# Will this change to a Trainium2 kernel pass its check?

The kernel runs 3 model parts in a row (falcon, hunyuan, whisper) on the 8 cores of one Trainium2 chip. It is written with Tile and Bass and kept as a source tree under src/, which a build step joins into one file. The check builds it, runs it in the instruction-level simulator with the race detector on, and compares the outputs with a reference. The source before the change passes.

## The change

~~~diff
--- a/src/common/ffn.py
+++ b/src/common/ffn.py
@@ -25,6 +25,7 @@
         for r in range(8):
             nc.tensor.matmul(ps[rows, 128 * j:128 * j + 128], recv[:, r, j, :], env.consts.ident[:],
                              start=False, stop=j == count - 1 and r == 7)
+        yield pe_us(8 * 128)
     return ps[rows, :]
 def total_few(env, recv, bias, n, span, banks):
     nc, count = env.nc, recv.shape[2]
@@ -93,8 +94,8 @@
         for j in range(0, count, 4):
             k = min(4, count - j)
             c = slice(128 * (m0 + j), 128 * (m0 + j + k))
-            close(total(env, recv[:, :, j:j + k, :], self.bias[:, c], rows, sum_banks[(j // 4) % len(sum_banks)]), c)
-            yield pe_us(8 * k * 128)
+            ps = yield from total(env, recv[:, :, j:j + k, :], self.bias[:, c], rows, sum_banks[(j // 4) % len(sum_banks)])
+            close(ps, c)
 def until_sent(gen):
     for us in gen:
         if us == SENT:
--- a/src/hunyuan/self_attn.py
+++ b/src/hunyuan/self_attn.py
@@ -20,7 +20,7 @@
             for c in range(2):
                 nc.tensor.matmul(ps[:, c, 0:HALF], q[:, head, 128 * i:128 * i + 128], k[:, head, HALF * c:HALF * c + HALF], start=True, stop=True)
             nc.vector.reduce_max(low[:, i:i + 1], ps[:, :, 0:HALF], axis=AX.XY)
-            env.filler.warm(0.27)
+            env.fill(0.5)
             yield 0.4
         split_max(env, low[:], self.pad[head], M_ROW)
     def max_rows(self, head, turn_bank):
--- a/src/hunyuan/stages.py
+++ b/src/hunyuan/stages.py
@@ -75,7 +75,6 @@
         att.max_rows(1, 6)
         close(0)
         run(att.head(1, (0, 2), (4, 5)))
-        env.fill(0.5)
         close(1)
         env.filler.finish()
         flat, mix_t = mix[:].rearrange("p r h e -> p (r h e)"), env.tile("h_mixt", [128, KD, OWN], BF, self.map.exps[1].start)
~~~

## Review

The change makes total in src/common/ffn.py a generator, swaps a warm for env.fill(0.5) in src/hunyuan/self_attn.py, and drops one fill in src/hunyuan/stages.py. Question: how is total defined in src/common/ffn.py, and which PSUM bank does it use?

~~~text
$ cat -n src/common/ffn.py | sed -n '1,80p'
1	from contextlib import nullcontext
2	from src.common.order import pe_us
3	from src.common.types import ACTF, BF, F32
4	from src.common.vectors import add_row
5	SENT = 0.0
6	PAUSE = 1e3
7	def up(env, weight, kd, h, cores, m, hid, bias, bank):
8	    nc, t = env.nc, h.shape[3]
9	    n = cores.stop - cores.start
10	    ps = env.bank("up_ps", [128, n, t], F32, bank)
11	    for k in range(kd):
12	        nc.tensor.matmul(ps[:], weight(k), h[:, cores, k, :], start=k == 0, stop=k == kd - 1)
13	    last = nc.scalar.activation(hid[:, m, :], ps[:].rearrange("p r t -> p (r t)"), ACTF.Gelu_apprx_tanh, bias=bias)
14	    return pe_us(kd * n * t), last
15	def down(env, weight, mh, hid, bank):
16	    ps = env.bank("dn_ps", [128, hid.shape[2]], F32, bank)
17	    for m in range(mh):
18	        env.nc.tensor.matmul(ps[:], weight(m), hid[:, m, :], start=m == 0, stop=m == mh - 1)
19	    return ps
20	def total(env, recv, bias, rows, bank):
21	    nc, count, n = env.nc, recv.shape[2], rows.stop - rows.start
22	    ps = env.bank("sum_ps", [128, 128 * count], F32, bank)
23	    add_row(env, ps[rows, :], bias, n)
24	    for j in range(count):
25	        for r in range(8):
26	            nc.tensor.matmul(ps[rows, 128 * j:128 * j + 128], recv[:, r, j, :], env.consts.ident[:],
27	                             start=False, stop=j == count - 1 and r == 7)
28	    return ps[rows, :]
29	def total_few(env, recv, bias, n, span, banks):
30	    nc, count = env.nc, recv.shape[2]
31	    ps = env.bank("few_ps", [128, count, n], F32, banks[0])
32	    for r in range(8):
33	        nc.tensor.matmul(ps[:], env.consts.ident[:], recv[:, r, :, :], start=r == 0, stop=r == 7)
34	    sums = env.tile("few_sums", [128, count, n], F32, span)
35	    nc.vector.tensor_copy(sums[:], ps[:])
36	    blocks = []
37	    for i, j0 in enumerate(range(0, count, 4)):
38	        k = min(4, count - j0)
39	        out = env.bank("few_out", [n, 128 * k], F32, banks[i])
40	        add_row(env, out[:], bias[:, 128 * j0:128 * (j0 + k)], n)
41	        for j in range(k):
42	            nc.tensor.matmul(out[:, 128 * j:128 * j + 128], sums[:, j0 + j, :], env.consts.ident32[:], start=False, stop=j == k - 1)
43	        blocks.append(out[:])
44	    return blocks
45	class Sums:
46	    def __init__(self, env, weight, mh, bias, send_at, recv_at):
47	        self.env, self.weight, self.mh, self.bias = env, weight, mh, bias
48	        self.send_at, self.recv_at, self.n = send_at, recv_at, 0
49	        self.few = None
50	        self.dense = ()
51	    def pipelined(self, pieces, m0, count, send, banks):
52	        env, groups = self.env, [(j, piece) for j in range(count) for piece in pieces]
53	        def steps(i):
54	            j, (hid, _, _) = groups[i]
55	            c = slice(128 * (m0 + j), 128 * (m0 + j) + 128)
56	            return [(self.weight(m, c), hid[:, m, :]) for m in range(self.mh)]
57	        def out(i, ps):
58	            return ps[:, 0:groups[i][1][0].shape[2]]
59	        def evacuate(i, ps):
60	            j, (_, place, view) = groups[i]
61	            return env.evac.copy(place(send, j), view(out(i, ps)), only=engine(i))
62	        def engine(i):
63	            return ("act", "dve")[(i // len(pieces) + i) % 2]
64	        wide = max(hid.shape[2] for hid, _, _ in pieces)
65	        env.pipeline.run("dn_ps", len(groups), [128, wide], banks, steps, evacuate, self.dense, [send], engine, out)
66	    def run(self, pieces, m0, count, rows, close, banks, sum_banks, stream=None, early=False):
67	        env, t, n = self.env, rows.stop - rows.start, 0
68	        send = env.tile("send", [128, 8, count, t], BF, self.send_at[self.n % len(self.send_at)])
69	        recv = env.tile("recv", [128, 8, count, t], BF, self.recv_at[self.n % len(self.recv_at)])
70	        flat = "p r j t -> p r (j t)"
71	        to = recv[:].rearrange(flat)
72	        self.n += 1
73	        with env.exchange.open(to, stream=stream) if early else nullcontext() as ex:
74	            if self.dense:
75	                self.pipelined(pieces, m0, count, send, banks)
76	            for j in range(0 if self.dense else count):
77	                c = slice(128 * (m0 + j), 128 * (m0 + j) + 128)
78	                for hid, place, view in pieces:
79	                    ps = down(env, lambda m: self.weight(m, c), self.mh, hid, banks[n % len(banks)])
80	                    n += 1
~~~

total takes one bank via env.bank and accumulates 8 matmuls per j; with the change it pauses after each j while sum_ps accumulates. The lines shown end before the caller. Question: what does run do around the close call, and what is SENT, PAUSE and until_sent used for?

~~~text
$ cat -n src/common/ffn.py | sed -n '80,150p'
80	                    n += 1
81	                    env.evac.copy(place(send, j), view(ps[:]))
82	                    yield pe_us(self.mh * hid.shape[2])
83	            if early:
84	                ex.all_to_all(send[:].rearrange(flat))
85	        if not early:
86	            env.exchange.all_to_all(to, send[:].rearrange(flat), stream=stream)
87	        yield SENT
88	        if t < 32 and count > 8:
89	            for i, ps in enumerate(total_few(env, recv, self.bias, t, self.few, sum_banks)):
90	                close(ps, slice(128 * (m0 + 4 * i), 128 * (m0 + min(count, 4 * i + 4))))
91	            yield 3.0
92	            return
93	        for j in range(0, count, 4):
94	            k = min(4, count - j)
95	            c = slice(128 * (m0 + j), 128 * (m0 + j + k))
96	            close(total(env, recv[:, :, j:j + k, :], self.bias[:, c], rows, sum_banks[(j // 4) % len(sum_banks)]), c)
97	            yield pe_us(8 * k * 128)
98	def until_sent(gen):
99	    for us in gen:
100	        if us == SENT:
101	            return
102	        yield us
103	def lagged(gens, lag, before_last=None, done=lambda i: None, pause=False):
104	    waiting = []
105	    for i, gen in enumerate(gens):
106	        yield from until_sent(gen)
107	        waiting.append((i, gen))
108	        if len(waiting) > lag:
109	            first, gen = waiting.pop(0)
110	            yield from gen
111	            done(first)
112	    for i, gen in waiting:
113	        if before_last and i == len(gens) - 1:
114	            before_last()
115	        if pause and i == len(gens) - 1:
116	            yield PAUSE
117	        yield from gen
118	        done(i)
~~~

The first lines showed total with a plain return of ps[rows, :]. Question: which lines in src/ call total, until_sent, PAUSE or Sums, so that a caller left on the plain form would show?

~~~text
$ grep -rnE '\btotal\(|import.*total|until_sent|PAUSE|SENT|Sums\(|sum_ps|\.total\b' src
src/hunyuan/close.py:2:from src.common.ffn import until_sent
src/hunyuan/close.py:46:        run(until_sent(down))
src/hunyuan/ffn.py:36:        sums = ffn.Sums(env, lambda m, c: env.stream.take(f"h_wdn{m // 2 * 2}")[:, m % 2, c], MH, bias, send_at, recv_at)
src/whisper/ffn.py:33:    ps = env.bank("w_sum_ps", [T, SLICE], F32, banks[0])
src/common/vectors.py:7:        self.total = sum(self.counts)
src/common/vectors.py:8:        assert self.total <= 128
src/common/vectors.py:9:        self.raw = env.tile(name + "_raw", [self.total, 128], BF, temp)
src/common/vectors.py:18:        out = self.tile = env.tile(self.name + "_col", [128, self.total], F32, span)
src/common/vectors.py:19:        ps = env.bank(self.name + "_ps", [128, self.total], BF, bank)
src/common/vectors.py:20:        nc.tensor.transpose(ps[:], self.raw[:], env.consts.ident[0:self.total, 0:self.total])
src/common/ffn.py:5:SENT = 0.0
src/common/ffn.py:6:PAUSE = 1e3
src/common/ffn.py:20:def total(env, recv, bias, rows, bank):
src/common/ffn.py:22:    ps = env.bank("sum_ps", [128, 128 * count], F32, bank)
src/common/ffn.py:87:        yield SENT
src/common/ffn.py:96:            close(total(env, recv[:, :, j:j + k, :], self.bias[:, c], rows, sum_banks[(j // 4) % len(sum_banks)]), c)
src/common/ffn.py:98:def until_sent(gen):
src/common/ffn.py:100:        if us == SENT:
src/common/ffn.py:106:        yield from until_sent(gen)
src/common/ffn.py:116:            yield PAUSE
src/falcon/ffn.py:2:from src.common.ffn import lagged, until_sent
src/falcon/ffn.py:24:        self.sums = ffn.Sums(env, lambda m, c: env.stream.take(f"f_wdn{m // 2 * 2}")[:, m % 2, c], MH, b_down, send_at, recv_at)
src/falcon/ffn.py:47:            yield from until_sent(gen)
~~~

Line 96 of src/common/ffn.py calls total, and the grep showed no other caller; Sums is built in src/hunyuan/ffn.py line 36 and src/falcon/ffn.py line 24. Question: what does the falcon side hand to run, and with what lag?

~~~text
$ cat -n src/falcon/ffn.py | sed -n '1,80p'
1	from src.common import ffn
2	from src.common.ffn import lagged, until_sent
3	from src.common.owners import OWN2, REST
4	from src.common.types import ACTF, ALU
5	from src.falcon.config import KD, MH, NEXT_M, PIECE
6	FIRST = ((0, 3), (3, 3), (6, 3), (9, 2))
7	LATER = ((NEXT_M, 3), (NEXT_M + 3, 2))
8	SLOT, SENDS, RECVS = 3 * OWN2 * 8 * 2, 4, 4
9	def up(env, cols, h, hid_tile, first, banks):
10	    weights = [env.stream.take(f"f_wup{k}") for k in range(0, KD, 4)]
11	    tile, bias = cols
12	    hid = hid_tile[:, :, first:first + 8 * PIECE]
13	    def steps(m):
14	        return [(weights[k // 4][:, k % 4, 128 * m:128 * m + 128], h[:, :, k, :]) for k in range(KD)]
15	    def gelu(m, ps):
16	        return env.nc.scalar.activation(hid[:, m, :], ps[:].rearrange("p r t -> p (r t)"), ACTF.Gelu_apprx_tanh, bias=bias[:, m:m + 1])
17	    env.pipeline.run("f_up_ps", MH, [128, 8, PIECE], banks, steps, gelu, [h, *weights], [hid_tile, tile])
18	def piece(hid, at, q):
19	    return (hid, lambda send, j: send[:, :, j, at:at + PIECE * q].rearrange("p r (q t) -> p q r t", q=q),
20	            lambda ps: ps.rearrange("p (q r t) -> p q r t", q=q, t=PIECE))
21	class Down:
22	    def __init__(self, env, b_down, x1, y, hid_x, hid_y, hid_b, send_at, recv_at):
23	        self.env, self.x1, self.y = env, x1, y
24	        self.sums = ffn.Sums(env, lambda m, c: env.stream.take(f"f_wdn{m // 2 * 2}")[:, m % 2, c], MH, b_down, send_at, recv_at)
25	        self.reads = [hid_x, hid_y] + [env.stream.take(f"f_wdn{m}") for m in range(0, MH, 2)]
26	        self.next, self.rest = [piece(hid_x, 0, 2), piece(hid_y, 2 * PIECE, 1)], [piece(hid_b, 0, 1)]
27	    def run(self, pieces, m0, count, rows, *how, early=False):
28	        def close(ps, c):
29	            self.env.nc.vector.tensor_tensor(self.y[rows, c], ps, self.x1[rows, c], ALU.add)
30	        return self.sums.run(pieces, m0, count, rows, close, *how, early=early)
31	    def first(self, *how):
32	        self.sums.dense = self.reads
33	        gens = [self.run(self.next, m0, count, slice(0, OWN2), *how, early=True) for m0, count in FIRST]
34	        def before_last():
35	            self.sums.dense = ()
36	            self.env.fill(7.0)
37	        yield from lagged(gens, 2, before_last)
38	    def later(self, *how):
39	        gens = [self.run(self.next, m0, count, slice(0, OWN2), *how) for m0, count in LATER]
40	        gens += [self.run(self.rest, m0, 8, slice(OWN2, OWN2 + REST), *how) for m0 in (0, 8)]
41	        return Later(gens)
42	class Later:
43	    def __init__(self, gens):
44	        self.gens = gens
45	    def products(self):
46	        for gen in self.gens:
47	            yield from until_sent(gen)
48	    def sums(self, which):
49	        for gen in self.gens[which]:
50	            yield from gen
~~~

The falcon lines show down pieces and closes passed through, with the bank lists arriving in *how, not shown yet. The first change touches the falcon and hunyuan paths alike. Question: what do the run and fill helpers and the interleaving of generators in src/common/order.py do at a yield?

~~~text
$ cat -n src/common/order.py | sed -n '1,80p'
1	from collections import deque
2	from concourse import mybir
3	from src.common.types import F32
4	WARM_US, WARM_BANK = 0.133, 7
5	def run(gen):
6	    for _ in gen:
7	        pass
8	def merge(main, other, ahead=0):
9	    gens = [other] * ahead + [main]
10	    for g in gens:
11	        next(g, None)
12	    live = [main, other]
13	    while live:
14	        for g in list(live):
15	            if next(g, live) is live:
16	                live.remove(g)
17	class Fill:
18	    def __init__(self, env):
19	        self.env, self.queue = env, deque()
20	    def add(self, gen):
21	        self.queue.append(gen)
22	    def fill(self, us):
23	        while self.queue and us > 0:
24	            took = next(self.queue[0], None)
25	            if took is None:
26	                self.queue.popleft()
27	            else:
28	                us -= took
29	        self.warm(us)
30	    def warm(self, us):
31	        n = int(us / WARM_US)
32	        if n > 0:
33	            ps, zeros = self.env.bank("warm_ps", [128, 256], F32, WARM_BANK), self.env.consts.idle
34	            for _ in range(n):
35	                self.env.nc.tensor.matmul(ps[:], zeros[:, 0:128], zeros, start=True, stop=True)
36	    def finish(self, count=None):
37	        for _ in range(len(self.queue) if count is None else count):
38	            run(self.queue.popleft())
39	def behind(env, inst, other):
40	    env.tc.add_manual_dep(getattr(inst, "ins", inst), other.ins.name, mybir.DependencyInfo(mybir.DependencyClass.Sync, mybir.DependencyReason.DATA), reason="order")
41	def pe_us(columns):
42	    return columns / 1950.0
~~~

Fill.fill in src/common/order.py advances the generator at the head of the queue; warm only issues idle matmuls in bank 7. Reentry of a queued generator, bank overlap and tile orders are now possible hazards. Question: which function of src/hunyuan/self_attn.py holds the new env.fill?

~~~text
$ cat -n src/hunyuan/self_attn.py | sed -n '1,80p'
1	from src.common.softmax import max_rows, split_max, weigh
2	from src.common.types import ACTF, AX, BF, F32
3	from src.hunyuan.config import E, M_ROW, MINE, OWN, T, TILES
4	HALF = T // 2
5	class SelfAttention:
6	    def __init__(self, env, q, k, v, span, exps):
7	        self.env, self.q, self.k, self.v = env, q, k, v
8	        self.low = [env.tile("h_low", [128, TILES], F32, span) for _ in range(MINE)]
9	        self.inv = [env.tile("h_inv", [OWN, 8], F32, span) for _ in range(MINE)]
10	        self.pad = [env.tile("h_pad", [128, TILES, M_ROW + 2], BF, span) for _ in range(MINE)]
11	        self.rows = env.tile("h_rows", [OWN, 8, MINE, E], BF, span)
12	        self.p_at = [span.start for span in exps]
13	        for t in self.pad:
14	            env.nc.gpsimd.memset(t[:], 0.0)
15	    def row_max(self, head, bank_pairs):
16	        env, nc, q, k = self.env, self.env.nc, self.q, self.k
17	        low = self.low[head]
18	        for i in range(TILES):
19	            ps = env.bank("h_s_ps", [128, 2, 512], F32, bank_pairs[i % len(bank_pairs)])
20	            for c in range(2):
21	                nc.tensor.matmul(ps[:, c, 0:HALF], q[:, head, 128 * i:128 * i + 128], k[:, head, HALF * c:HALF * c + HALF], start=True, stop=True)
22	            nc.vector.reduce_max(low[:, i:i + 1], ps[:, :, 0:HALF], axis=AX.XY)
23	            env.filler.warm(0.27)
24	            yield 0.4
25	        split_max(env, low[:], self.pad[head], M_ROW)
26	    def max_rows(self, head, turn_bank):
27	        for c in range(2):
28	            max_rows(self.env, self.pad[head], slice(3 * c, 3 * c + 3), M_ROW, self.q[M_ROW:M_ROW + 2, head, HALF * c:HALF * c + HALF], turn_bank)
29	    def head(self, head, bank_pairs, out_banks):
30	        env, nc, q, k, v = self.env, self.env.nc, self.q, self.k, self.v
31	        p = env.tile("h_p", [128, TILES, T], BF, self.p_at[head % 2])
32	        for j in range(TILES):
33	            ps = env.bank("h_st_ps", [128, 2, 512], F32, bank_pairs[j % len(bank_pairs)])
34	            for c in range(2):
35	                nc.tensor.matmul(ps[:, c, 0:HALF], k[:, head, 128 * j:128 * j + 128], q[:, head, HALF * c:HALF * c + HALF], start=True, stop=True)
36	            nc.scalar.activation(p[:, j, :].rearrange("p (c t) -> p c t", c=2), ps[:, :, 0:HALF], ACTF.Exp)
37	            yield 0.4
38	        def sums():
39	            for c in range(2):
40	                owners = slice(4 * c, 4 * c + 4)
41	                yield from weigh(env, lambda r: [(j, p[:, j, OWN * r:OWN * r + OWN]) for j in range(TILES)],
42	                                 lambda j: v[:, j, head, 0:E + 1], owners, E, self.rows[:, owners, head, :], self.inv[head][:, owners], out_banks[c])
43	        self.pending = sums()
~~~

Question: in src/hunyuan/stages.py, what runs around the attention heads, and in which banks?

~~~text
$ cat -n src/hunyuan/stages.py | sed -n '1,80p'
1	from contextlib import contextmanager
2	from src.common.consts import fill
3	from src.common.norms import norm_turn
4	from src.common.order import merge, run
5	from src.common.turn import turn_all
6	from src.common.types import ALU, BF, F32
7	from src.common.vectors import row, rows_of
8	from src.hunyuan import cross, qkv
9	from src.hunyuan.before import Before
10	from src.hunyuan.close import Close
11	from src.hunyuan.config import BLOCKS3, D, E, EPS, HEADS, KD, M_ROW, MINE, N4, OWN, T, TILES, V_W
12	from src.hunyuan.self_attn import SelfAttention
13	class Hunyuan(Before, Close):
14	    def __init__(self, env, sbuf_map):
15	        self.env, self.map = env, sbuf_map
16	        keep = sbuf_map.keep.again()
17	        self.small = keep.sub(1024)
18	        self.keep = keep.sub(keep.left)
19	    def attention_input(self, x):
20	        env, ins, temp = self.env, self.env.ins, self.map.tail.again()
21	        self.x = x
22	        self.rows = rows_of(env, "h_bqkv", [ins[f"hunyuan_b_{n}"] for n in "qkv"], temp), row(env, "h_bo", ins["hunyuan_b_o"], temp)
23	        mine = env.tile("h_ht", [128, KD, OWN], BF, temp)
24	        self.h = env.tile("h_hall", [128, KD, T], BF, self.map.hall.start)
25	        @contextmanager
26	        def opened():
27	            with env.exchange.open(self.h[:].rearrange("p k (r t) -> p k r t", t=OWN)) as ex:
28	                yield lambda: ex.gather(mine[:], "R p k t -> S p k R t")
29	        norm_turn(env, mine, x, EPS, self.mod[1], self.mod[0], temp, "h_n1", (0, 1), 6.0, opened)
30	        env.stream.hold(self.h[:])
31	    def make_room(self):
32	        env, span = self.env, self.map.qkv.again()
33	        self.q, self.k = (env.tile(n, [128, MINE, T], BF, span) for n in ("h_q", "h_k"))
34	        self.v = env.tile("h_v", [128, TILES, MINE, V_W], BF, span)
35	        self.mix_at = span
36	        fill(env.nc.gpsimd, self.q[64:128, :, :], 0)
37	        fill(env.nc.gpsimd, self.k[64:128, :, :], 0)
38	        fill(env.nc.gpsimd, self.k[M_ROW:M_ROW + 2, :, :], 1)
39	        env.nc.gpsimd.memset(self.v[:, :, :, E:V_W], 1.0)
40	    def projections(self, between):
41	        env, q, k, v = self.env, self.q, self.k, self.v
42	        self.mix = env.tile("h_mix", [OWN, 8, MINE, E], BF, self.mix_at)
43	        project = qkv.Project(env, self.h, self.rows[0], (self.gain["qn"], self.gain["kn"]), q, k, v, self.map.exps)
44	        ps = project.multiply(0, (0, 1, 2, 3), 4)
45	        for pair in range(qkv.PAIRS):
46	            n = project.norm(pair, ps)
47	            if pair + 1 < qkv.PAIRS:
48	                ps = project.multiply(pair + 1, (0, 1, 2, 3), 4)
49	            else:
50	                env.stream.done("h_wqkv")
51	                env.fill(3.0)
52	            if pair == 0:
53	                between()
54	            else:
55	                env.fill(2.0)
56	            project.turn(pair, n, (5, 6))
57	        env.filler.finish()
58	        self.att = SelfAttention(env, q, k, v, self.map.pads.again(), self.map.exps)
59	    def attention(self, whisper):
60	        env, nc, att, mix, span = self.env, self.env.nc, self.att, self.mix, self.map.late_x.again()
61	        self.x1, self.xb_at = env.tile("h_x1", [OWN, D], F32, span), span.take(D * 2)
62	        self.xb = env.tile("h_xb", [OWN, D], BF, self.xb_at)
63	        b_cq, b_co = (row(env, f"h_b{n}", env.ins[f"hunyuan_b_{n}"], span) for n in ("cq", "co"))
64	        self.late_rows = b_cq, b_co, row(env, "h_bdown", env.ins["hunyuan_b_down"], self.map.b_down.again())
65	        def close(head):
66	            with env.exchange.open(mix[:, :, head, :]) as ex:
67	                run(att.pending)
68	                ex.all_to_all(att.rows[:, :, head, :])
69	        run(att.row_max(0, (0, 2)))
70	        second = att.row_max(1, (0,))
71	        for _ in range(3):
72	            next(second)
73	        att.max_rows(0, 6)
74	        merge(att.head(0, (2,), (4, 5)), second)
75	        att.max_rows(1, 6)
76	        close(0)
77	        run(att.head(1, (0, 2), (4, 5)))
78	        env.fill(0.5)
79	        close(1)
80	        env.filler.finish()
~~~

row_max in src/hunyuan/self_attn.py now calls env.fill(0.5) in each step; att.row_max is used in Hunyuan.attention with banks (0, 2) and (0,), heads with (4, 5), turns in 6. projections ends with filler.finish. Question: who adds generators to the filler, and where do fill and finish get called?

~~~text
$ grep -rnE 'filler|env\.fill\(|def fill|\.finish\(|\.attention\(|row_max\(|WARM' src
src/hunyuan/stages.py:51:                env.fill(3.0)
src/hunyuan/stages.py:55:                env.fill(2.0)
src/hunyuan/stages.py:57:        env.filler.finish()
src/hunyuan/stages.py:69:        run(att.row_max(0, (0, 2)))
src/hunyuan/stages.py:70:        second = att.row_max(1, (0,))
src/hunyuan/stages.py:78:        env.fill(0.5)
src/hunyuan/stages.py:80:        env.filler.finish()
src/hunyuan/stages.py:83:        env.filler.warm(4.5)
src/hunyuan/stages.py:97:        env.filler.add(whisper.before((6, 7)))
src/hunyuan/stages.py:109:            env.filler.warm(1.0)
src/hunyuan/stages.py:116:        env.fill(2.0)
src/hunyuan/stages.py:121:            env.fill(1.5)
src/hunyuan/close.py:23:        env.fill(5.0)
src/hunyuan/close.py:43:        env.fill(6.0)
src/hunyuan/close.py:47:        env.fill(4.5)
src/hunyuan/self_attn.py:15:    def row_max(self, head, bank_pairs):
src/hunyuan/self_attn.py:23:            env.filler.warm(0.27)
src/whisper/stages.py:53:        env.filler.finish()
src/whisper/stages.py:55:        env.filler.add(more)
src/whisper/stages.py:63:        env.fill(0.5)
src/whisper/stages.py:67:        env.fill(7.0)
src/whisper/stages.py:75:        env.fill(1.0)
src/whisper/stages.py:77:        env.fill(1.0)
src/whisper/stages.py:82:        env.fill(12.0)
src/whisper/cross.py:18:            env.fill(1.0)
src/whisper/cross.py:26:    env.fill(1.0)
src/whisper/ffn.py:19:    env.fill(1.0)
src/schedule.py:24:        env.exchange, env.evac, env.filler = Exchange(env), Evac(env), Fill(env)
src/schedule.py:33:    falcon.attention(hunyuan.fetch)
src/schedule.py:34:    env.filler.add(hunyuan.before(sbuf_map.hall.again(), (6, 7)))
src/schedule.py:38:        env.filler.finish()
src/schedule.py:45:    env.fill(11.0)
src/schedule.py:47:    env.filler.add(falcon.close())
src/schedule.py:48:    hunyuan.attention(whisper)
src/schedule.py:56:        env.filler.finish()
src/common/order.py:4:WARM_US, WARM_BANK = 0.133, 7
src/common/order.py:22:    def fill(self, us):
src/common/order.py:31:        n = int(us / WARM_US)
src/common/order.py:33:            ps, zeros = self.env.bank("warm_ps", [128, 256], F32, WARM_BANK), self.env.consts.idle
src/common/consts.py:4:def fill(engine, tile, value):
(49 lines in all)
~~~

src/schedule.py line 47 adds falcon.close() to the filler and line 48 then runs hunyuan.attention, so the new fill in row_max can start falcon.close earlier. Question: what is placed before and after those lines?

~~~text
$ cat -n src/schedule.py | sed -n '1,75p'
1	from src.common.arena import Arena
2	from src.common.consts import Consts
3	from src.common.env import Env
4	from src.common.evac import Evac
5	from src.common.exchange import Exchange
6	from src.common.order import Fill
7	from src.common.pipeline import Pipeline
8	from src.common.stream import Stream
9	from src.common.types import BF, ENG
10	from src.falcon import plan as falcon_plan
11	from src.falcon.stages import Falcon
12	from src.hunyuan import plan as hunyuan_plan
13	from src.hunyuan.config import D, OWN
14	from src.hunyuan.stages import Hunyuan
15	from src.sbuf_map import SbufMap
16	from src.whisper import plan as whisper_plan
17	from src.whisper.config import D as WD, T as WT
18	from src.whisper.stages import Whisper
19	def run(tc, ins, outs):
20	    pools = tc.sbuf_pool(name="sbuf", bufs=1), tc.psum_pool(name="psum", bufs=1)
21	    with pools[0] as sbuf, pools[1] as psum, tc.manual_schedule(engines={ENG.SP, ENG.PE, ENG.Pool}):
22	        env, sbuf_map = Env(tc, ins, outs, Arena(sbuf, psum)), SbufMap()
23	        env.consts = Consts(env, sbuf_map.const)
24	        env.exchange, env.evac, env.filler = Exchange(env), Evac(env), Fill(env)
25	        env.stream, env.pipeline = Stream(env, sbuf_map.ring), Pipeline(env)
26	        ffn = falcon_plan.ffn_loads(ins)
27	        env.stream.plan(falcon_plan.qkv_loads(ins) + falcon_plan.out_loads(ins) + ffn[:3] + ffn[4:-1])
28	        env.stream.plan(hunyuan_plan.loads(ins) + whisper_plan.loads(ins))
29	        layers(env, sbuf_map)
30	def layers(env, sbuf_map):
31	    falcon, hunyuan, whisper = Falcon(env, sbuf_map), Hunyuan(env, sbuf_map), Whisper(env, sbuf_map)
32	    falcon.projections()
33	    falcon.attention(hunyuan.fetch)
34	    env.filler.add(hunyuan.before(sbuf_map.hall.again(), (6, 7)))
35	    falcon.output()
36	    falcon.send()
37	    def send_before():
38	        env.filler.finish()
39	        hunyuan.send_before()
40	    falcon.up({1: send_before, 3: lambda: hunyuan.modulation(6)})
41	    hunyuan.make_room()
42	    falcon.down_first(sbuf_map.hand.again())
43	    whisper.fetch_vectors()
44	    hunyuan.attention_input(falcon.y[0:OWN, 0:D])
45	    env.fill(11.0)
46	    hunyuan.projections(falcon.sum_columns)
47	    env.filler.add(falcon.close())
48	    hunyuan.attention(whisper)
49	    hunyuan.cross_attention()
50	    whisper.fetch_rows()
51	    hunyuan.norm3()
52	    x_at = sbuf_map.hand.start + D * 2
53	    x = env.tile("w_x", [WT, WD], BF, x_at)
54	    more = hunyuan.feed_next(x[:])
55	    def close():
56	        env.filler.finish()
57	        hunyuan.store()
58	    whisper.run(x, x_at, more, falcon.store, close)
~~~

Question: what exactly runs in close and down_first in src/falcon/stages.py, and which stores follow?

~~~text
$ cat -n src/falcon/stages.py | sed -n '105,175p'
105	            top.rows(head, 7)
106	            merge(att.head(head, rows[head // 2], (3, 4), (5, 6)), following, 1)
107	        close(HEADS - 1)
108	        env.stream.hold(self.all_mix[:, 1, :, :])
109	    def output(self):
110	        env, plan = self.env, self.plan
111	        self.x1 = env.tile("f_x1", [128, D], F32, plan.att.end - D * 4)
112	        loads = plan_loads(env.ins)
113	        self.last_down = loads[-1]
114	        self.norm = Norm2(env, self.own, self.x1, self.gain, self.bias, plan.small, plan.rest.start + 4096)
115	        mix.project(env, self.all_mix, self.b_o, self.norm, (0, 1, 2, 3))
116	        env.stream.side(loads[KD // 4 - 1], plan.rest.start + 75008)
117	        self.norm.finish()
118	        env.fill(2.5)
119	    def send(self):
120	        env = self.env
121	        span = self.plan.rest.again()
122	        self.hid_x = env.tile("f_hidx", [128, MH, 512], BF, span)
123	        self.hid_y = env.tile("f_hidy", [128, MH, 256], BF, span)
124	        self.hid_b = env.tile("f_hidb", [128, MH, 256], BF, span)
125	        self.slots = span.again_from()
126	        self.alls = [env.tile("f_h2all", [128, 8, KD, PIECE], BF, span) for _ in range(4)]
127	        mine = Span(self.plan.rest.start + 70912, 4096)
128	        self.norm.send(0, self.alls[0], mine, 4)
129	        env.stream.hold(self.alls[0][:])
130	        env.stream.done(*[f"f_wo1{r}" for r in range(8)], last=f"f_wup{KD - 8}")
131	        for q in range(1, 4):
132	            self.norm.send(q, self.alls[q], mine, 4 + q % 2)
133	        env.stream.hold(self.alls[3][:])
134	        env.stream.side(self.last_down, self.plan.rest.start + 62464)
135	        env.stream.pump()
136	        env.fill(3.5)
137	    def up(self, between):
138	        env = self.env
139	        for q, (hid, first) in enumerate(((self.hid_x, 0), (self.hid_x, 256), (self.hid_y, 0), (self.hid_b, 0))):
140	            between.get(q, lambda: None)()
141	            ffn.up(env, (self.cols_tile, self.cols["b_up"]), self.alls[q], hid, first, (0, 1, 2, 3))
142	        env.stream.done(*[f"f_wup{k}" for k in range(0, KD - 4, 4)])
143	    def down_first(self, hand_over):
144	        env = self.env
145	        self.y = env.tile("f_y", [128, D], BF, hand_over)
146	        at = [self.slots.take(ffn.SLOT) for _ in range(ffn.SENDS + ffn.RECVS)]
147	        self.down = ffn.Down(env, self.b_down, self.x1, self.y, self.hid_x, self.hid_y, self.hid_b, at[:ffn.SENDS], at[ffn.SENDS:])
148	        first = self.down.first((0, 1, 2, 3), (4, 5))
149	        self.later = self.down.later((6, 7), (6, 7))
150	        env.filler.add(self.later_products())
151	        run(first)
152	    def later_products(self):
153	        yield from self.later.products()
154	        self.env.stream.done(*[f"f_wdn{m}" for m in range(0, MH - 2, 2)])
155	    def sum_columns(self):
156	        run(self.later.sums(slice(0, 2)))
157	    def close(self):
158	        env = self.env
159	        yield from self.later.sums(slice(2, 4))
160	        self.every = env.nc.dram_tensor("falcon_every", [8, 128, D], BF, addr_space="Shared")
161	        env.exchange.gather(self.every[:, :, :], self.y[:], "R p f -> S R p f", "late")
162	    def store(self):
163	        for block in BLOCKS:
164	            dst, src = rows_in_order(self.env.outs[0], self.every, *block, slice(0, D))
165	            self.env.nc.sync.dma_start(out=dst, in_=src)
~~~

Falcon.close drives later.sums(slice(2, 4)), with sum banks (6, 7); so falcon sums share banks 6 and 7 with the hunyuan turn (bank 6) and warm (bank 7). Hazard A: a sum_ps tile on bank 6 or 7, open across a yield, may meet the turn in bank 6. Hazard B: falcon sums earlier than their recv data. Hazard C: fills reentering. Question: what are TILES, REST, T, OWN and M_ROW in the configuration?

~~~text
$ grep -rnE '\b(TILES|REST|OWN2|PIECE|NEXT_M|T|OWN|M_ROW|SLICE|MINE)\b.*= ' src
src/hunyuan/config.py:2:T, D, HID = 768, 1408, 6144
src/hunyuan/config.py:3:OWN, TILES = OWN2, 6
src/hunyuan/config.py:5:MINE = 2
src/hunyuan/config.py:15:M_ROW = 96
src/whisper/config.py:1:T, D, HID = 96, 1280, 5120
src/whisper/config.py:12:M_ROW = E
src/whisper/config.py:14:SLICE = D // 8
src/whisper/ffn.py:36:        nc.tensor.matmul(ps[:], env.consts.ident[0:T, 0:T], recv[:, r, :], start=False, stop=r == 7)
src/common/owners.py:1:NEXT, MORE, REST = 12, 84, 32
src/common/owners.py:2:OWN2 = NEXT + MORE
src/falcon/config.py:1:T, D, HID = 1024, 2048, 8192
src/falcon/config.py:4:TILES = T // 128
src/falcon/config.py:7:PIECE = 32
src/falcon/config.py:10:NEXT_M = 11
~~~

TILES is 6 in src/hunyuan/config.py; REST is 32, so line 88 of ffn.py is false for the falcon sums. Four steps per chunk: fills 1-4 in bank 6, 5-8 in 7, 9-12 in 6; nine fills precede stages.py line 73. Question: which bank does max_rows in src/common/softmax.py take and what does it do with it?

~~~text
$ grep -rnE . src/common/softmax.py
1:from src.common.types import ALU, F32
2:def split_max(env, low, pad, at):
3:    nc = env.nc
4:    nc.vector.tensor_scalar(pad[:, :, at], low, -1.0, None, ALU.mult)
5:    nc.vector.scalar_tensor_tensor(pad[:, :, at + 1], low, -1.0, pad[:, :, at], ALU.mult, ALU.subtract)
6:def max_rows(env, pad, tiles, at, dst, bank):
7:    nc = env.nc
8:    p, n = pad.shape[0], tiles.stop - tiles.start
9:    ps = env.bank("max_ps", [128, n, p], F32, bank)
10:    for i in range(n):
11:        nc.tensor.matmul(ps[0:at + 2, i, :], pad[:, tiles.start + i, 0:at + 2], env.consts.ident[0:p, 0:p], start=True, stop=True)
12:    nc.scalar.copy(dst, ps[at:at + 2, :, :].rearrange("p n t -> p (n t)"))
13:def weigh(env, weights, values, tiles, width, rows, inv, bank):
14:    nc, p = env.nc, rows.shape[0]
15:    n = tiles.stop - tiles.start
16:    out = env.bank("weigh_ps", [p, n, width + 2], F32, bank)
17:    for i in range(n):
18:        steps = [(w, values(j)) for j, w in weights(tiles.start + i)]
19:        for s, (w, v) in enumerate(steps):
20:            nc.tensor.matmul(out[:, i, 0:width + 1], w, v, start=s == 0, stop=s == len(steps) - 1)
21:        yield 0.04 * len(steps)
22:    nc.vector.reciprocal(inv, out[:, :, width])
23:    nc.vector.tensor_tensor(rows, out[:, :, 0:width], inv.unsqueeze(2).broadcast_to([p, n, width]), ALU.mult)
~~~

max_rows takes the bank it is handed for max_ps, through env.bank. Other hazards stay open: the bank 7 sharing in later fills, and the earlier reads of recv. Question: does the check stop on bank 6?

## Verdict

1. total (src/common/ffn.py 20-28) now yields after each j with sum_ps open; before, line 96 issued total and close without a yield between. row_max now calls env.fill(0.5) per tile.
2. schedule.py 47 queues falcon.close(), whose later sums use banks (6, 7) (src/falcon/stages.py 149, 159). stages.py 57 emptied the queue before.
3. REST is 32, so the branch at ffn.py 88 is not taken for the falcon sums. Each sum_ps holds four j, and each yield is 1024/1950 = 0.525 us, above 0.5: one step per fill. Fills 1-4 use bank 6, 5-8 bank 7, 9-12 bank 6.
4. stages.py 69 makes 6 fills (TILES = 6), lines 71-72 make 3. Fill 9 leaves a sum_ps in bank 6 with one of four j issued.
5. Line 73 then allocates max_ps in bank 6 (softmax.py 9). Its first matmul must wait for the last use of sum_ps: the remaining matmuls and the DVE add of falcon/ffn.py 29. PE keeps written order (schedule.py 21), and those matmuls come behind max_ps. Neither can go first.
6. Reentry: row_max is run from attention, not from the queue (stages.py 69-74), so it does not fire. Closing of bank 7 and of the recv reads was not worked through; both stay open but weigh less than the cycle.
Result: deadlock, likely reported by the build.

Forecast: deadlock.

## The check

~~~text
tile_stack_falcon_hunyuan_whisper.py: 49 modules, 2124 lines
E   concourse.bass_interp.DeadlockException: Deadlock detected!
E   Tile h_wcq8_4690 (needed by I-7783, InstRemoteWaitInc from src/common/stream.py:45) is waiting for a slot of tag 'offset=38400 bytes=2816 bufs=1 align_bytes=32' of pool 'sbuf' (bufs=1); live tiles on the bytes of that tag's free slots: h_wo0_3041.
E   Tile max_ps_4363 (needed by I-4364, InstMatmult from src/common/softmax.py:11) is waiting for a slot of tag 'offset=12288 bytes=2048 bufs=1 align_bytes=32' of pool 'psum' (bufs=1); all of that tag's slots are held by sum_ps_4353.
E   If the tiles on a line above must be live at the same time, raise bufs= for their tag or give some of them another tag.
E   If tiles on the same bytes must be live at the same time, give one of them other bytes, for example with offset= or a larger ring window.
Core 0 deadlocked waiting for tile slot h_wcq8_4690 (space=SB, bytes=360448, tag=Some("offset=38400 bytes=2816 bufs=1 align_bytes=32_sbuf_95")) in I-7783
Core 0 deadlocked waiting for tile slot max_ps_4363 (space=PSUM, bytes=262144, tag=Some("offset=12288 bytes=2048 bufs=1 align_bytes=32_psum_98")) in I-4364
(cores stuck: [0]; every core's waits and its program are in check.log)
1 failed
~~~

## Finding the cause

The build stopped on bank 6 (12288 / 2048): max_ps_4363 waits for the bank that sum_ps_4353 holds. A cure must also keep every other fill with an open sum_ps safe. Question: in src/hunyuan/stages.py from line 80, which banks do fills and turns use?

~~~text
$ cat -n src/hunyuan/stages.py | sed -n '80,140p'
80	        flat, mix_t = mix[:].rearrange("p r h e -> p (r h e)"), env.tile("h_mixt", [128, KD, OWN], BF, self.map.exps[1].start)
81	        temp = env.tile("h_gated", [OWN, D], F32, self.map.exps[0].start)
82	        env.filler.warm(4.5)
83	        for i, (k0, count) in enumerate(((0, 4), (4, 4), (8, 3))):
84	            turn_all(env, mix_t[:, k0:k0 + count, :], flat[:, 128 * k0:], OWN, 128, count, (4 + i % 2,))
85	        def take(n, ps):
86	            at, width = BLOCKS3[n]
87	            c = slice(at, at + width)
88	            nc.vector.tensor_tensor(temp[:, c], ps, self.gates[0][:, c], ALU.mult)
89	            nc.vector.tensor_tensor(self.xb[:, c], temp[:, c], self.x[:, c], ALU.add)
90	            nc.gpsimd.tensor_tensor(self.x1[:, c], temp[:, c], self.x[:, c], ALU.add)
91	        names = [f"h_wo{k}" for k in range(KD)]
92	        cross.output(env, mix_t, lambda k: env.stream.take(names[k])[:, 0, :], self.rows[1], names, take, (0, 1, 2), f"h_wcq{KD - 1}")
93	        whisper.make_room()
94	        whisper.fetch()
95	        env.stream.pump()
96	        env.filler.add(whisper.before((6, 7)))
97	    def cross_attention(self):
98	        env, nc = self.env, self.env.nc
99	        span = self.map.cross.again()
100	        env.stream.side(self.w_up0, self.map.w_up0.start)
101	        b_cq, b_co, self.b_down = self.late_rows
102	        x_t, mix_t = (env.tile(n, [128, KD, OWN], BF, span) for n in ("h_xt", "h_mixt"))
103	        q_t = env.tile("h_cq", [128, HEADS, OWN], BF, span)
104	        nc.gpsimd.memset(q_t[64:128, :, :], 0.0)
105	        mix = env.tile("h_cmix", [OWN, HEADS, E], BF, span)
106	        self.stats = env.tile("h_n3_st", [OWN, 3, 6], F32, span)
107	        for i, (k0, count) in enumerate(((0, 4), (4, 4), (8, 3))):
108	            env.filler.warm(1.0)
109	            turn_all(env, x_t[:, k0:k0 + count, :], self.xb[:, 128 * k0:], OWN, 128, count, (4 + i % 2,))
110	        turn = cross.queries(env, x_t, b_cq, self.gain["cqn"], q_t, span, (0, 1, 2, 3), (4, 5))
111	        att = cross.Attend(env, q_t, self.k_all, self.v_all, mix, self.map.attend.again())
112	        flat, done = mix[:].rearrange("p h e -> p (h e)"), 0
113	        turn(0)
114	        att.scores(0, 0)
115	        env.fill(2.0)
116	        turn(1)
117	        for g in range(HEADS // 4):
118	            if g + 1 < HEADS // 4:
119	                att.scores(g + 1, 2 * ((g + 1) % 2))
120	            env.fill(1.5)
121	            att.sums(g, 4, 5)
122	            upto = (g + 1) * N4 // 128
123	            turn_all(env, mix_t[:, done:upto, :], flat[:, 128 * done:], OWN, 128, upto - done, (4,))
124	            done = upto
125	        def take(n, ps):
126	            at, width = BLOCKS3[n]
127	            c = slice(at, at + width)
128	            nc.vector.tensor_tensor(self.x1[:, c], ps, self.x1[:, c], ALU.add)
129	            nc.vector.bn_stats(self.stats[:, n, :], self.x1[:, c])
130	        names = [f"h_wco{k}" for k in range(KD)]
131	        cross.output(env, mix_t, lambda k: env.stream.take(names[k])[:, 0, :], b_co, names, take, (0, 1, 2))
~~~

Question: which banks does src/hunyuan/close.py hand to down and its sums?

~~~text
$ cat -n src/hunyuan/close.py | sed -n '1,75p'
1	from src.common.arena import Span
2	from src.common.ffn import until_sent
3	from src.common.norms import inv_sqrt, normalize
4	from src.common.order import run
5	from src.common.owners import BLOCKS, MORE, NEXT, rows_in_order
6	from src.common.types import BF, F32
7	from src.hunyuan.config import CHUNKS, D, EPS, KD, MH, OWN
8	from src.hunyuan.ffn import ALL_CHUNKS, Part
9	LAST = 128 * CHUNKS[-1][0]
10	PARTS = {len(CHUNKS) - 2: slice(0, LAST), len(CHUNKS) - 1: slice(LAST, D)}
11	class Close:
12	    def norm3(self):
13	        env, nc, span = self.env, self.env.nc, Span(self.map.qkv.start + 8448, 6144)
14	        temp = Span(self.map.cross.start + 12288, 6144)
15	        self.next_t = env.tile("h_next_t", [128, KD, NEXT], BF, span)
16	        self.more_t = env.tile("h_more_t", [128, KD, MORE], BF, span)
17	        self.x_more = env.tile("h_x_more", [MORE, D], F32, self.map.late_x.start + D * 6)
18	        mv, inv = env.tile("h_n3_mv", [OWN, 2], F32, temp), env.tile("h_n3_inv", [OWN, 1], F32, temp)
19	        xn = env.tile("h_n3_xn", [OWN, D], BF, temp)
20	        nc.vector.bn_aggr(mv[:], self.stats[:])
21	        inv_sqrt(env, inv[:], mv[:, 1:2], EPS, temp, "h_n3")
22	        normalize(env, xn[:], self.x1[:], mv[:, 0:1], inv[:])
23	        env.fill(5.0)
24	        parts = [env.bank("h_n3_ps", [128, 6, OWN], BF, b) for b in (4, 5)]
25	        for k in range(KD):
26	            nc.tensor.transpose(parts[k // 6][:, k % 6, :], xn[:, 128 * k:128 * k + 128], env.consts.ident[0:OWN, 0:OWN])
27	        def modulate_part(dst, t0, n):
28	            for k in range(KD):
29	                c = slice(k, k + 1)
30	                env.evac.affine(dst[:, k, :], parts[k // 6][:, k % 6, t0:t0 + n], self.mod[4][:, c], self.mod[3][:, c])
31	        self.part = Part(env, "h_next", NEXT, self.x1, self.gates[1])
32	        with self.part.opened(self.map.next.again()) as send:
33	            modulate_part(self.next_t, 0, NEXT)
34	            send(self.next_t)
35	        modulate_part(self.more_t, NEXT, MORE)
36	        nc.gpsimd.dma_start(out=self.x_more[:], in_=self.x1[NEXT:OWN, :])
37	    def feed_next(self, x):
38	        env, part, span = self.env, self.part, self.map.next.again()
39	        span.take(part.bytes)
40	        part.y = self.y_next = env.tile("h_y_next", [NEXT, D], BF, self.map.hand.start)
41	        self.y_more = env.tile("h_y_more", [MORE, D], BF, self.xb_at)
42	        self.more = Part(env, "h_more", MORE, self.x_more, self.gates[1], self.y_more)
43	        env.fill(6.0)
44	        run(part.up(self.b_up, 1, span, (0, 1, 2)))
45	        down = part.down(self.late_rows[2], ALL_CHUNKS, (span.sub(MH * 4 * NEXT * 8),), span, (0, 1, 2), (3, 4, 5), early=True)
46	        run(until_sent(down))
47	        env.fill(4.5)
48	        with env.exchange.open(x) as ex:
49	            run(down)
50	            ex.gather(self.y_next[:, 0:x.shape[1]], "R p f -> S (R p) f")
51	        with self.more.opened(self.map.more.again()) as send:
52	            send(self.more_t)
53	        return self.feed_more(self.map.more_hid.again())
54	    def feed_more(self, span):
55	        env = self.env
56	        self.every = env.nc.dram_tensor("hunyuan_every", [8, OWN, D], BF, addr_space="Shared")
57	        def collect(i):
58	            c = PARTS.get(i)
59	            if c:
60	                env.exchange.run([(self.every[:, 0:NEXT, c], self.y_next[:, c], {"repeat": "R p f -> S R p f"}),
61	                                  (self.every[:, NEXT:OWN, c], self.y_more[:, c], {"repeat": "R p f -> S R p f"})], "late")
62	        yield from self.more.up(self.b_up, 2, span, (6, 7), last=True)
63	        yield from self.more.down(self.late_rows[2], CHUNKS, (self.map.next.again(), self.map.w_up0.again()), span, (6, 7), (6, 7), "late", done=collect)
64	        env.stream.done(*[f"h_wdn{m}" for m in range(0, MH, 2)])
65	    def store(self):
66	        for c in PARTS.values():
67	            for block in BLOCKS[0:2]:
68	                dst, src = rows_in_order(self.env.outs[1], self.every, *block, c)
69	                self.env.nc.sync.dma_start(out=dst, in_=src)
~~~

Question: which banks does whisper use around the fills in src/whisper/stages.py while the generator more is in the queue?

~~~text
$ cat -n src/whisper/stages.py | sed -n '20,99p'
20	                    Columns(env, "w_bck1", [("b", cb[256:G], 64)], temp)]
21	        self.b_cv = row(env, "w_bcv", ins["whisper_b_cv"], temp)
22	    def fetch(self):
23	        for load, span in zip(plan.loads_before(self.env.ins), self.map.audio_w):
24	            self.env.stream.side(load, span.start)
25	        mem = self.map.mem.start
26	        self.mem_at, self.mems = (mem, mem + 2560, mem + 5120), {}
27	        for j in range(3):
28	            cross_kv.fetch(self.env, self.mems, j, self.mem_at)
29	        cross_kv.constant_rows(self.env, self.k_t)
30	    def before(self, banks):
31	        env = self.env
32	        self.cols, two, one = (v.turn(self.keep, banks[0]) for v in self.vec)
33	        b_ck = env.tile("w_bck", [128, 3], F32, self.keep)
34	        env.nc.vector.tensor_copy(b_ck[:, 0:2], two["b"])
35	        env.nc.vector.tensor_copy(b_ck[:, 2:3], one["b"])
36	        yield from cross_kv.run(env, self.mems, self.b_cv, b_ck[:], self.k_t, self.v, self.mem_at, self.map.frames_t, banks)
37	    def fetch_rows(self):
38	        env, ins, keep = self.env, self.env.ins, self.map.small3.again()
39	        bias = rows_of(env, "w_bqkv", [ins[f"whisper_b_{n}"] for n in "qkv"], keep)
40	        self.rows = [bias] + [row(env, f"w_b{n}", ins[f"whisper_b_{n}"], keep) for n in ("o", "cq", "co", "up", "down")]
41	        self.small = keep
42	    def run(self, x, y_at, more, quiet, close):
43	        env, nc, cols = self.env, self.env.nc, self.cols
44	        bias, b_o, b_cq, b_co, b_up, b_down = self.rows
45	        keep, temp = self.small, self.map.temp3
46	        x1 = env.tile("w_x1", [T, D], F32, self.map.rows3.start)
47	        q_t, k_t = (env.tile(n, [128, HEADS, T], BF, keep) for n in ("w_q", "w_k"))
48	        v = env.tile("w_v", [T, HEADS, V_W], BF, keep)
49	        mix = env.tile("w_mix", [T, HEADS, E], BF, keep)
50	        h = env.tile("w_h", [128, KD, T], BF, keep)
51	        nc.gpsimd.memset(v[:], 1.0)
52	        norm_turn(env, h, x, EPS, cols["g_a"], cols["b_a"], temp.again(), "w_n", (4, 5), 9.0)
53	        env.filler.finish()
54	        cross_kv.swap(env, self.k_t, self.v)
55	        env.filler.add(more)
56	        names = [f"w_wqkv{k}" for k in range(0, KD, 2)]
57	        ps = self_attn.project(env, h, [env.stream.take(n) for n in names], bias, 3, (0, 1, 2))
58	        env.stream.done(*names)
59	        t = temp.again()
60	        self_attn.to_rows(env, q_t, ps[0], SCALE, t, 3)
61	        self_attn.to_rows(env, k_t, ps[1], 1.0, t, 4)
62	        env.evac.copy(v[:, :, 0:E], ps[2][:].rearrange("p (h e) -> p h e", h=HEADS))
63	        env.fill(0.5)
64	        self_attn.attend(env, q_t, k_t, v, mix, t, (5, 3, 4))
65	        t = temp.again()
66	        every = wide.gather_mix(env, mix, t, 4)
67	        env.fill(7.0)
68	        wide.project(env, "o", every, b_o, x, x1, t, 0)
69	        norm_turn(env, h, x1[:], EPS, cols["g_c"], cols["b_c"], temp.again(), "w_n", (4, 5), 14.0)
70	        t = temp.again()
71	        q_t = env.tile("w_cq", [128, HEADS, T], BF, t)
72	        nc.gpsimd.memset(q_t[E:128, :, :], 0.0)
73	        ps = self_attn.project(env, h, [env.stream.take("w_wcq")], b_cq, 1, (0,))
74	        env.stream.done("w_wcq")
75	        env.fill(1.0)
76	        self_attn.to_rows(env, q_t, ps[0], SCALE, t, 4)
77	        env.fill(1.0)
78	        quiet()
79	        cross.attend(env, q_t, self.k_t, self.v, mix, t, (0, 2), 4, (0, 1), 5)
80	        t = temp.again()
81	        every = wide.gather_mix(env, mix, t, 4)
82	        env.fill(12.0)
83	        wide.project(env, "co", every, b_co, x1, x1, t, 0)
84	        norm_turn(env, h, x1[:], EPS, cols["g_m"], cols["b_m"], temp.again(), "w_n", (4, 5), 14.0)
85	        t = temp.again()
86	        y = env.tile("w_y", [T, D], BF, y_at)
87	        ffn.run(env, h, b_up, b_down, x1, y, t, (0, 1, 2, 3), close)
88	        env.nc.sync.dma_start(out=env.outs[2][:, :], in_=y[:])
~~~

The pages showed whisper main steps and cross attention on banks 0-5, with the queued generators on 6 and 7; feed_more keeps products and sums in one generator. Bank 4 is free at the two max_rows calls, as weigh runs later. Question: does src/common call warm or use bank 6 or 7?

~~~text
$ grep -rnE 'warm\(|fill\(|, 7\)|\(6,|, 6\)|WARM|, 7,' src/common
src/common/order.py:4:WARM_US, WARM_BANK = 0.133, 7
src/common/order.py:22:    def fill(self, us):
src/common/order.py:29:        self.warm(us)
src/common/order.py:30:    def warm(self, us):
src/common/order.py:31:        n = int(us / WARM_US)
src/common/order.py:33:            ps, zeros = self.env.bank("warm_ps", [128, 256], F32, WARM_BANK), self.env.consts.idle
src/common/consts.py:4:def fill(engine, tile, value):
src/common/env.py:6:    def fill(self, us):
src/common/env.py:7:        self.filler.fill(us)
src/common/norms.py:50:    env.fill(fill)
~~~

Question: which lines of src/whisper and which of src/common, src/hunyuan or src/falcon allocate a bank?

~~~text
$ grep -rnE '\.bank\(' src
src/hunyuan/cross_kv.py:22:        ps = env.bank("h_ckv_ps", [128, 2 * MINE * E], F32, banks[j])
src/hunyuan/cross.py:11:        self.ps = [env.bank("h_y_ps", [OWN, width], F32, b) for b, (_, width) in zip(banks, blocks)]
src/hunyuan/cross.py:40:        ps = env.bank("h_cs_ps", [OWN, 4, MEM], F32, bank)
src/hunyuan/close.py:24:        parts = [env.bank("h_n3_ps", [128, 6, OWN], BF, b) for b in (4, 5)]
src/hunyuan/modulate.py:12:    ps = env.bank("h_cond_ps", [128, KD], BF, bank)
src/hunyuan/modulate.py:28:        ps = env.bank("h_mod_ps", [1, PART], F32, banks[n % len(banks)])
src/hunyuan/modulate.py:51:    ps = env.bank("h_mod_turn", [128, 6 * KD], F32, bank)
src/hunyuan/self_attn.py:19:            ps = env.bank("h_s_ps", [128, 2, 512], F32, bank_pairs[i % len(bank_pairs)])
src/hunyuan/self_attn.py:33:            ps = env.bank("h_st_ps", [128, 2, 512], F32, bank_pairs[j % len(bank_pairs)])
src/hunyuan/qkv.py:17:            qk = env.bank("h_qk_ps", [128, QK], F32, banks[(2 * pair + i) % len(banks)])
src/hunyuan/qkv.py:18:            vp = env.bank("h_v_ps", [128, MINE * E], F32, v_bank)
src/whisper/cross_kv.py:35:        ps = env.bank("w_cv_ps", [128, G], F32, banks[1])
src/whisper/cross_kv.py:42:            ps = env.bank("w_ck_ps", [128, 128], F32, banks[(0, 1, 1)[c]])
src/whisper/cross.py:13:            ps = env.bank("w_cs_ps", [T, 2, 512], F32, pairs[half])
src/whisper/cross.py:22:    ps = env.bank("w_m_ps", [128, HEADS, T], F32, turn_bank)
src/whisper/cross.py:27:    out = env.bank("w_co_ps", [T, HEADS, V_W], F32, out_bank)
src/whisper/cross.py:32:            ps = env.bank("w_cst_ps", [128, 4, T], F32, pair[g % 2])
src/whisper/wide.py:9:    ps = env.bank("turn_ps", [128, n, T], BF, bank)
src/whisper/wide.py:22:        ps = env.bank("w_y_ps", [T, SLICE], F32, bank)
src/whisper/self_attn.py:7:    ps = [env.bank("w_p_ps", [T, G], F32, b) for b in banks[:parts]]
src/whisper/self_attn.py:23:    ps = env.bank("w_s_ps", [T, HEADS, T], F32, banks[0])
src/whisper/self_attn.py:31:    out = env.bank("w_o_ps", [T, HEADS, V_W], F32, banks[2])
src/whisper/ffn.py:13:        ps = env.bank("w_up_ps", [T, width], F32, banks[n])
src/whisper/ffn.py:26:        ps = env.bank("w_dn_ps", [T, N4], F32, banks[n])
src/whisper/ffn.py:33:    ps = env.bank("w_sum_ps", [T, SLICE], F32, banks[0])
src/common/turn.py:4:    ps = env.bank("turn_ps", [128, count, n], BF, bank)
src/common/turn.py:12:        ps = env.bank("turn_ps", [128, n, rows], BF, banks[i % len(banks)])
src/common/order.py:33:            ps, zeros = self.env.bank("warm_ps", [128, 256], F32, WARM_BANK), self.env.consts.idle
src/common/vectors.py:19:        ps = env.bank(self.name + "_ps", [128, self.total], BF, bank)
src/common/ffn.py:10:    ps = env.bank("up_ps", [128, n, t], F32, bank)
src/common/ffn.py:16:    ps = env.bank("dn_ps", [128, hid.shape[2]], F32, bank)
src/common/ffn.py:22:    ps = env.bank("sum_ps", [128, 128 * count], F32, bank)
src/common/ffn.py:32:    ps = env.bank("few_ps", [128, count, n], F32, banks[0])
src/common/ffn.py:40:        out = env.bank("few_out", [n, 128 * k], F32, banks[i])
src/common/softmax.py:9:    ps = env.bank("max_ps", [128, n, p], F32, bank)
src/common/softmax.py:16:    out = env.bank("weigh_ps", [p, n, width + 2], F32, bank)
src/common/pipeline.py:13:        tiles = [env.bank(name, shape, F32, b) for b in banks]
src/common/norms.py:55:            ps = env.bank("turn_ps", [128, count, n], BF, banks[i % len(banks)])
src/falcon/norm1.py:33:            ps = env.bank("f_n1_ps", [128, 8, 128], BF, banks[half])
src/falcon/mix.py:12:    ps = [env.bank("f_y_ps", [128, 512], F32, b) for b in banks]
(47 lines in all)
~~~

src/common/norms.py line 50 calls env.fill, which warms bank 7 when the queue is empty; its turn banks there came as arguments, (0, 1) and (4, 5) at the calls read. Question: with the two turns of max_rows moved from bank 6 to bank 4, does the build order the kernel and do the outputs match?

max_ps_4363 (src/common/softmax.py 9, 11) waits for psum offset 12288, bank 6, held by sum_ps_4353. The change made total in src/common/ffn.py yield after each j and put env.fill(0.5) in each row_max step. falcon.close() was queued in src/schedule.py 47 with sum banks (6, 7). A step is 1024/1950 = 0.525 us, so a fill takes one step: 6 + 3 = 9 fills come before src/hunyuan/stages.py 73, fills 1-4 on bank 6, 5-8 on bank 7, and fill 9 opens bank 6 again. Line 73 writes max_ps there while three j of that sum come later in PE's written order. The yield in total and the new fill in row_max likely set it off together. The h_wcq8 wait on h_wo0 is likely only what follows from the stopped PE.

~~~diff
--- a/src/hunyuan/stages.py
+++ b/src/hunyuan/stages.py
@@ -70,9 +70,9 @@
         second = att.row_max(1, (0,))
         for _ in range(3):
             next(second)
-        att.max_rows(0, 6)
+        att.max_rows(0, 4)
         merge(att.head(0, (2,), (4, 5)), second)
-        att.max_rows(1, 6)
+        att.max_rows(1, 4)
         close(0)
         run(att.head(1, (0, 2), (4, 5)))
         close(1)
~~~

The check likely passes. Bank 4 is first used by weigh in close(0), after both turns, and the row_max and head tiles of that stretch lie in banks 0 to 3. The falcon sums keep banks 6 and 7 to themselves until filler.finish() at src/hunyuan/stages.py 79.

~~~text
tile_stack_falcon_hunyuan_whisper.py: 49 modules, 2124 lines
Relative error of output 0 in the simulator: 4.584e-03
Relative error of output 1 in the simulator: 4.956e-03
Relative error of output 2 in the simulator: 6.627e-03
1 passed
~~~

The fix was run again with one part left out at a time (lines of the changed kernel):
- src/hunyuan/stages.py:73: needed; without it: E   concourse.bass_interp.DeadlockException: Deadlock detected!
- src/hunyuan/stages.py:75: not needed, the check passes without it.

What is left of the fix, which passes:

~~~diff
--- a/src/hunyuan/stages.py
+++ b/src/hunyuan/stages.py
@@ -70,7 +70,7 @@
         second = att.row_max(1, (0,))
         for _ in range(3):
             next(second)
-        att.max_rows(0, 6)
+        att.max_rows(0, 4)
         merge(att.head(0, (2,), (4, 5)), second)
         att.max_rows(1, 6)
         close(0)
~~~

## Why

The changed total in src/common/ffn.py yields after each j, before its sum_ps is closed. The new env.fill(0.5) in row_max advances falcon.close() one j per fill. By count, nine fills precede src/hunyuan/stages.py line 73, and the ninth leaves sum_ps in bank 6 with one j of four written. Line 73 put max_ps there, ahead of the other three in PE's written order. The build stopped with max_ps_4363 waiting for sum_ps_4353; moving line 73 to bank 4 passed. Line 75 passes on bank 6: by count, twelve fills precede it, so only the DVE add remains. No run took out the yield or the fill alone. In these runs, max_ps failed in a bank whose sum_ps still had matmuls to be written after it, and held where none were left.

Read before the verdict: src/common/ffn.py:1-80, src/common/ffn.py:80-150, src/falcon/ffn.py:1-80, src/common/order.py:1-80, src/hunyuan/self_attn.py:1-80, src/hunyuan/stages.py:1-80, src/schedule.py:1-75, src/falcon/stages.py:105-175.
